# Will this change to a Trainium2 kernel pass its check?

The kernel runs 3 model parts in a row (gemma270, modernb, openelm) on the 8 cores of one Trainium2 chip. It is written with Tile and Bass and kept as a source tree under src/, which a build step joins into one file. The check builds it, runs it in the instruction-level simulator with the race detector on, and compares the outputs with a reference. The source before the change passes.

## The change

~~~diff
--- a/src/common/arena.py
+++ b/src/common/arena.py
@@ -1,3 +1,4 @@
+from math import prod
 from concourse import mybir
 F32, BF16 = mybir.dt.float32, mybir.dt.bfloat16
 WIDTH = {F32: 4, BF16: 2}
@@ -34,11 +35,15 @@
         nc.alloc_sbuf_tensor("slab", [P, self.base - nc.sbuf_base + total], mybir.dt.uint8)
         self.shelf = {name: Shelf(self, name) for name in MAP}
         self.bank = []
+        self.where = {}
         for size in PSUM:
             tensor = nc.alloc_psum_tensor(f"psum{len(self.bank)}", [P, 512 * size], F32)
+            self.where[tensor.name] = "psum", 2048 * len(self.bank), 2048 * size
             self.bank += [Bank(tensor, i) for i in range(size)]
     def at(self, name, shape, dtype, offset):
-        return self.nc.alloc_sbuf_tensor_at(name, list(shape), dtype, offset=offset)
+        tensor = self.nc.alloc_sbuf_tensor_at(name, list(shape), dtype, offset=offset)
+        self.where[tensor.name] = "sbuf", offset, prod(shape[1:]) * WIDTH[dtype]
+        return tensor
 class Bank:
     def __init__(self, psum, i):
         self.psum, self.first = psum, 512 * i
--- /dev/null
+++ b/src/common/flow.py
@@ -0,0 +1,128 @@
+import numpy as np
+from src.common.arena import WIDTH
+QUEUES = {"tensor": "pe", "scalar": "act", "vector": "dve", "gpsimd": "pool"}
+LANES = list(QUEUES.values())
+class Op:
+    def __init__(self, lane, at, engine, method, args, kwargs):
+        self.lane, self.at, self.engine, self.method, self.args, self.kwargs = lane, at, engine, method, args, kwargs
+        self.waits, self.marked, self.value, self.tensors, self.known = [], False, 0, {}, None
+class Queue:
+    def __init__(self, flow, lane, engine):
+        self.flow, self.lane, self.engine = flow, lane, engine
+    def __getattr__(self, method):
+        return lambda *args, **kwargs: self.flow.add(self.lane, self.engine, method, args, kwargs)
+class Recorder:
+    def __init__(self, flow, nc):
+        self.nc = nc
+        for queue, lane in QUEUES.items():
+            setattr(self, queue, Queue(flow, lane, getattr(nc, queue)))
+    def __getattr__(self, name):
+        return getattr(self.nc, name)
+class Memory:
+    def __init__(self):
+        self.writer = {}
+        self.reader = {}
+        self.bank = {}
+    def words(self, table, key):
+        if key not in table:
+            table[key] = np.full((4, 512), -1, np.int32)
+        return table[key]
+class Flow:
+    def __init__(self, k, name):
+        self.k, self.name = k, name
+        self.ops, self.order, self.memory = [], {lane: [] for lane in LANES}, Memory()
+        self.known = {lane: dict.fromkeys(LANES, -1) for lane in LANES}
+    def __enter__(self):
+        assert not self.k.flow, "a flow is open"
+        self.nc, self.k.flow = Recorder(self, self.k.nc), self
+        return self
+    def __exit__(self, *error):
+        self.k.flow = None
+        if not error[0]:
+            self.issue()
+    def place(self, ap):
+        where = self.k.arena.where.get(ap.tensor.name)
+        assert where, f"{ap.tensor.name} has no place in the arena"
+        space, base, size = where
+        width = WIDTH[ap.dtype]
+        row = size // width
+        (step, count), *dims = ap.ap
+        first, at = divmod(ap.offset, row)
+        last = first + (step // row) * (count - 1) if count > 1 else first
+        groups = list(range(first // 32, last // 32 + 1))
+        at = np.array([at])
+        for step, count in dims:
+            at = np.unique((at[:, None] + step * np.arange(count if step else 1)[None, :]).ravel())
+        words = (base + at * width) // 2
+        if space == "psum":
+            return groups, sorted({int(w) // 1024 for w in words})
+        if width == 4:
+            words = np.concatenate([words, words + 1])
+        return groups, {int(b): words[words // 512 == b] % 512 for b in np.unique(words // 512)}
+    def add(self, lane, engine, method, args, kwargs):
+        op = Op(lane, len(self.order[lane]), engine, method, args, kwargs)
+        number, memory = len(self.ops), self.memory
+        self.ops.append(op)
+        self.order[lane].append(op)
+        named = [(i == 0, a) for i, a in enumerate(args)] + [(n in ("out", "accum_out"), a) for n, a in kwargs.items()]
+        operands = [(out, a) for out, a in named if hasattr(a, "tensor") and hasattr(a, "ap")]
+        needs, placed = {}, []
+        for out, a in operands:
+            op.tensors[a.tensor.name] = a.tensor
+            groups, words = self.place(a)
+            placed.append((out, groups, words))
+            if isinstance(words, list):
+                for other in LANES:
+                    if other != lane:
+                        last = max(memory.bank.get((b, g, other), -1) for b in words for g in groups)
+                        needs[other] = max(needs.get(other, -1), last)
+                continue
+            for block, w in words.items():
+                found = set(np.unique(memory.words(memory.writer, block)[np.ix_(groups, w)]).tolist()) - {-1}
+                for other in (self.ops[n] for n in found):
+                    if other.lane != lane or (not out and lane != "pe"):
+                        needs[other.lane] = max(needs.get(other.lane, -1), other.at)
+                if out:
+                    for other in LANES:
+                        if other != lane and (block, other) in memory.reader:
+                            last = int(memory.reader[block, other][np.ix_(groups, w)].max())
+                            needs[other] = max(needs.get(other, -1), last)
+        self.wait(op, {other: at for other, at in needs.items() if at > self.known[lane][other]})
+        for out, groups, words in placed:
+            if isinstance(words, list):
+                memory.bank.update({(b, g, lane): op.at for b in words for g in groups})
+                continue
+            for block, w in words.items():
+                table = memory.words(memory.writer, block) if out else memory.words(memory.reader, (block, lane))
+                table[np.ix_(groups, w)] = number if out else op.at
+        return op
+    def wait(self, op, needs):
+        known = self.known[op.lane]
+        wanted = {other: self.order[other][at] for other, at in needs.items()}
+        for other, last in wanted.items():
+            if not any(o != other and w.known[other] >= last.at for o, w in wanted.items()):
+                last.marked = True
+                op.waits.append(last)
+        for last in wanted.values():
+            for lane in LANES:
+                known[lane] = max(known[lane], last.known[lane])
+        op.known = dict(known) | {op.lane: op.at}
+    def issue(self):
+        sems, table, last = self.k.lanes.next(), {}, {}
+        for op in self.ops:
+            last.update({(op.lane, name): op for name in op.tensors})
+        for op in last.values():
+            op.marked = True
+        for lane in LANES:
+            for i, op in enumerate(op for op in self.order[lane] if op.marked):
+                op.value = i + 1
+        with self.k.tc.tile_critical(name=self.name, done=table):
+            for op in self.ops:
+                for other in op.waits:
+                    op.engine.wait_ge(sems[other.lane], other.value)
+                inst = getattr(op.engine, op.method)(*op.args, **op.kwargs)
+                if op.marked:
+                    inst.then_inc(sems[op.lane], 1)
+            for (lane, name), op in last.items():
+                table.setdefault((sems[lane], op.value), []).append(op.tensors[name][:])
+
--- a/src/common/order.py
+++ b/src/common/order.py
@@ -12,13 +12,18 @@
         self.k, self.name, self.alone = k, name, alone
         self.count, self.seen, self.table = dict.fromkeys(LANES, 0), {}, {}
     def __enter__(self):
+        if self.k.flow:
+            return self
         self.sems = {"load": self.k.tc.alloc_semaphore(self.name)} if self.alone else self.k.lanes.next()
         self.guard = self.k.tc.tile_critical(name=self.name, done=self.table)
         self.guard.__enter__()
         return self
     def __exit__(self, *error):
-        return self.guard.__exit__(*error)
+        return None if self.k.flow else self.guard.__exit__(*error)
     def mark(self, lane, inst, by=1):
+        if self.k.flow:
+            assert lane != "load", "no loads in a flow"
+            return lane, 0
         inst.then_inc(self.sems[lane], by)
         self.count[lane] += by
         return lane, self.count[lane]
@@ -38,10 +43,14 @@
                 self.seen[id(engine), lane] = n
                 engine.wait_ge(self.sems[lane], n)
     def done(self, point, *tensors):
+        if self.k.flow:
+            return
         lane, n = point
         listed = {t[:].tensor.name: t[:] for t in tensors}
         self.table.setdefault((self.sems[lane], n), []).extend(listed.values())
     def ends(self, **lanes):
+        if self.k.flow:
+            return
         for lane in LANES:
             if self.count[lane]:
                 self.done((lane, self.count[lane]), *lanes.pop(lane, ()))
--- a/src/gemma/order.py
+++ b/src/gemma/order.py
@@ -1,6 +1,7 @@
 from functools import partial
 from src import ahead
 from src.common import consts, gains
+from src.common.flow import Flow
 from src.common.pulse import beat
 from src.gemma import attn, gate, kv, load, norm, proj, query
 from src.gemma.config import A, B, DOWN, ENTER, GROUPS, OUT
@@ -21,40 +22,52 @@
 def enter(k):
     pl, bank = k.g, k.arena.bank
     consts.build(k)
-    beat(k, 6, 5, 4)
-    for i, g in enumerate((pl.norm, pl.knorm, pl.qnorm)):
-        gains.turn(k, g, bank[(2, 5, 7)[i]])
-    load.enter(k, pl.tok[A])
-    beat(k, 6, 2, 4)
-    norm.gained(k, "g0", pl.tok[A], pl.norm[0])
-    norm.pre(k, "g0", pl.tok[A], (ENTER[A][2], 0))
-    beat(k, 6, 2, 4)
+    with Flow(k, "g_enter"):
+        beat(k, 6, 5, 4)
+        for i, g in enumerate((pl.norm, pl.knorm, pl.qnorm)):
+            gains.turn(k, g, bank[(2, 5, 7)[i]])
+        load.enter(k, pl.tok[A])
+        beat(k, 6, 2, 4)
+        norm.gained(k, "g0", pl.tok[A], pl.norm[0])
+        norm.pre(k, "g0", pl.tok[A], (ENTER[A][2], 0))
+        beat(k, 6, 2, 4)
     load.mask(k)
 def layer(k, l):
-    nc, pl, w = k.nc, k.g, k.gw[l]
+    pl, w = k.g, k.gw[l]
     a, b = (pl.tok[g] for g in GROUPS)
     if l == 0:
-        kv.project(k, l, a, w)
-        load.angles(k, a)
-        load.enter(k, b)
-        send_kv(k, l, a)
-        norm.gained(k, "g0", b, pl.norm[0])
-        norm.pre(k, "g0", b, (ENTER[B][2], 0))
+        with Flow(k, "g0_keys"):
+            kv.project(k, l, a, w)
+            load.angles(k, a)
+            load.enter(k, b)
+            kv.turn(k, l, a)
+        send(k, l, a)
+    with Flow(k, f"g{l}_ask"):
+        norm.gained(k, f"g{l}", b, pl.norm[l])
+        norm.pre(k, f"g{l}", b, ((ENTER[B][2], 0), DOWN[B][2])[l])
         query.project(k, l, a, w)
-    kv.project(k, l, b, w)
-    if l == 0:
-        load.angles(k, b)
-    send_kv(k, l, b)
-    query.project(k, l, b, w)
-    for t in (a, b):
-        query.roots(k, l, t)
-    k.stream.free(w.k, w.v, w.q)
+        kv.project(k, l, b, w)
+        if l == 0:
+            load.angles(k, b)
+        kv.turn(k, l, b)
+    send(k, l, b)
     k.stream.send(after=[b.ks, b.vs])
     if l == 0:
         ahead.masks(k)
-    attend(k, l, a, b, w)
-    k.stream.free(w.o)
+    with Flow(k, f"g{l}_attend"):
+        query.project(k, l, b, w)
+        for t in (a, b):
+            query.roots(k, l, t)
+        attend(k, l, a, b, w)
+    k.stream.free(w.k, w.v, w.q, w.o)
     k.stream.send()
+    with Flow(k, f"g{l}_gate"):
+        gated(k, l, a, b, w)
+    k.stream.free(w.gate, w.up, w.down)
+    if l == 0:
+        send(k, 1, a)
+def gated(k, l, a, b, w):
+    nc, pl = k.nc, k.g
     norm.post(k, f"g{l}_out", b, OUT[B], pl.norm[2 + l])
     norm.gained(k, f"g{l}_out", b, pl.norm[4 + l])
     gate.multiply(k, l, a, w, 0)
@@ -67,9 +80,6 @@
             gate.gelu(k, l, t, i)
             if t is b and i < 3:
                 gate.multiply(k, l, b, w, i + 1)
-    k.stream.free(w.gate, w.up)
-    if l == 1:
-        k.stream.send(1)
     nc.scalar.preload_act_table_set("natural_log_exp_and_others")
     proj.down(k, l, a, w)
     proj.down(k, l, b, w, range(2))
@@ -79,19 +89,14 @@
     else:
         hand.pick(k, a, 8, 32)
     proj.down(k, l, b, w, range(2, 5))
-    k.stream.free(w.down)
     if l == 0:
         norm.pre(k, "g1", a, DOWN[A][2])
     norm.post(k, f"g{l}_down", b, DOWN[B], pl.norm[6 + l])
     if l == 0:
         kv.project(k, 1, a, k.gw[1])
-        send_kv(k, 1, a)
-        norm.gained(k, "g1", b, pl.norm[1])
-        norm.pre(k, "g1", b, DOWN[B][2])
-        query.project(k, 1, a, k.gw[1])
-def send_kv(k, l, t):
+        kv.turn(k, 1, a)
+def send(k, l, t):
     pl = k.g
-    kv.turn(k, l, t)
     k.x.gather(
         f"g{l}{t.g.name}",
         (pl.keys[l][t.g][:].rearrange("p r e n -> p r (e n)"), t.ks[:].rearrange("p e n -> p (e n)"), "R p f -> S p R f", {}),
--- a/src/kernel.py
+++ b/src/kernel.py
@@ -8,7 +8,7 @@
 from src.openelm import plan as e_plan
 class Kernel:
     def __init__(self, tc, ins, outs):
-        self.tc, self.nc, self.ins, self.outs = tc, tc.nc, ins, outs
+        self.tc, self.ins, self.outs, self.flow = tc, ins, outs, None
         self.arena, self.lanes = Arena(tc.nc), Lanes(tc)
         self.stream = Stream(self)
         self.c, self.sq = consts.Consts(self), matrices.Matrices(self)
@@ -18,6 +18,9 @@
         self.m, self.mw = m_plan.Plan(self), m_plan.Weights(self)
         self.kpast = e_plan.past(self, "k_past")
         self.e, self.ew = e_plan.Plan(self), e_plan.Weights(self)
+    @property
+    def nc(self):
+        return self.flow.nc if self.flow else self.tc.nc
 def destinations(k):
     g, m, e = k.g, k.m, k.e
     kept = [t for l in range(2) for group in GROUPS for t in (g.keys[l][group], g.vals[l][group])]
~~~

## Review

The diff adds src/common/flow.py, whose issue() takes semaphores from k.lanes.next() and lists tensors in a done table, and inside a flow it makes enter, exit, done and ends in src/common/order.py do nothing and mark return count 0. What do Lanes.next(), the waits and the rest of src/common/order.py do with counts, engines and semaphores?

~~~text
$ cat -n src/common/order.py | sed -n '1,60p'
1	LANES = ("pe", "act", "dve", "pool", "load")
2	SETS = 2
3	class Lanes:
4	    def __init__(self, tc):
5	        self.sets = [{lane: tc.alloc_semaphore(f"s{i}_{lane}") for lane in LANES} for i in range(SETS)]
6	        self.turn = 0
7	    def next(self):
8	        self.turn += 1
9	        return self.sets[self.turn % SETS]
10	class Section:
11	    def __init__(self, k, name, alone=False):
12	        self.k, self.name, self.alone = k, name, alone
13	        self.count, self.seen, self.table = dict.fromkeys(LANES, 0), {}, {}
14	    def __enter__(self):
15	        self.sems = {"load": self.k.tc.alloc_semaphore(self.name)} if self.alone else self.k.lanes.next()
16	        self.guard = self.k.tc.tile_critical(name=self.name, done=self.table)
17	        self.guard.__enter__()
18	        return self
19	    def __exit__(self, *error):
20	        return self.guard.__exit__(*error)
21	    def mark(self, lane, inst, by=1):
22	        inst.then_inc(self.sems[lane], by)
23	        self.count[lane] += by
24	        return lane, self.count[lane]
25	    def pe(self, inst):
26	        return self.mark("pe", inst)
27	    def act(self, inst):
28	        return self.mark("act", inst)
29	    def dve(self, inst):
30	        return self.mark("dve", inst)
31	    def pool(self, inst):
32	        return self.mark("pool", inst)
33	    def load(self, inst):
34	        return self.mark("load", inst, 16)
35	    def wait(self, engine, *points):
36	        for lane, n in points:
37	            if self.seen.get((id(engine), lane), 0) < n:
38	                self.seen[id(engine), lane] = n
39	                engine.wait_ge(self.sems[lane], n)
40	    def done(self, point, *tensors):
41	        lane, n = point
42	        listed = {t[:].tensor.name: t[:] for t in tensors}
43	        self.table.setdefault((self.sems[lane], n), []).extend(listed.values())
44	    def ends(self, **lanes):
45	        for lane in LANES:
46	            if self.count[lane]:
47	                self.done((lane, self.count[lane]), *lanes.pop(lane, ()))
48	        assert not lanes, f"{self.name}: no marks on {list(lanes)}"
~~~

Lanes (lines 5-9) alternates two semaphore sets. In a flow mark returns count 0, and Section.wait (line 37) skips such a point because 0 < 0 is false, so inside a flow the waits between its instructions come from Flow. What does the old layer in src/gemma/order.py issue?

~~~text
$ cat -n src/gemma/order.py | sed -n '1,80p'
1	from functools import partial
2	from src import ahead
3	from src.common import consts, gains
4	from src.common.pulse import beat
5	from src.gemma import attn, gate, kv, load, norm, proj, query
6	from src.gemma.config import A, B, DOWN, ENTER, GROUPS, OUT
7	from src.modernb import enter as hand
8	def start(k):
9	    nc, pl = k.nc, k.g
10	    pid = nc.scalar.partition_id()
11	    load.small(k, nc.sync, pl.norm)
12	    load.small(k, nc.sync, pl.knorm, pl.qnorm)
13	    nc.scalar.preload_act_table_set("natural_log_exp_and_others")
14	    for t in pl.tok.values():
15	        load.rows(k, t, nc.scalar, pid)
16	        load.turns(k, t, nc.scalar, pid)
17	    k.stream.send(3)
18	    pid = nc.sync.partition_id()
19	    load.places(k, pid)
20	    return pid
21	def enter(k):
22	    pl, bank = k.g, k.arena.bank
23	    consts.build(k)
24	    beat(k, 6, 5, 4)
25	    for i, g in enumerate((pl.norm, pl.knorm, pl.qnorm)):
26	        gains.turn(k, g, bank[(2, 5, 7)[i]])
27	    load.enter(k, pl.tok[A])
28	    beat(k, 6, 2, 4)
29	    norm.gained(k, "g0", pl.tok[A], pl.norm[0])
30	    norm.pre(k, "g0", pl.tok[A], (ENTER[A][2], 0))
31	    beat(k, 6, 2, 4)
32	    load.mask(k)
33	def layer(k, l):
34	    nc, pl, w = k.nc, k.g, k.gw[l]
35	    a, b = (pl.tok[g] for g in GROUPS)
36	    if l == 0:
37	        kv.project(k, l, a, w)
38	        load.angles(k, a)
39	        load.enter(k, b)
40	        send_kv(k, l, a)
41	        norm.gained(k, "g0", b, pl.norm[0])
42	        norm.pre(k, "g0", b, (ENTER[B][2], 0))
43	        query.project(k, l, a, w)
44	    kv.project(k, l, b, w)
45	    if l == 0:
46	        load.angles(k, b)
47	    send_kv(k, l, b)
48	    query.project(k, l, b, w)
49	    for t in (a, b):
50	        query.roots(k, l, t)
51	    k.stream.free(w.k, w.v, w.q)
52	    k.stream.send(after=[b.ks, b.vs])
53	    if l == 0:
54	        ahead.masks(k)
55	    attend(k, l, a, b, w)
56	    k.stream.free(w.o)
57	    k.stream.send()
58	    norm.post(k, f"g{l}_out", b, OUT[B], pl.norm[2 + l])
59	    norm.gained(k, f"g{l}_out", b, pl.norm[4 + l])
60	    gate.multiply(k, l, a, w, 0)
61	    norm.pre(k, f"g{l}_out", b, OUT[B][2])
62	    gate.multiply(k, l, a, w, 1)
63	    nc.scalar.preload_act_table_set("gelu_apprx_tanh_and_others")
64	    gate.multiply(k, l, b, w, 0)
65	    for t in (a, b):
66	        for i in range(t.g.turns):
67	            gate.gelu(k, l, t, i)
68	            if t is b and i < 3:
69	                gate.multiply(k, l, b, w, i + 1)
70	    k.stream.free(w.gate, w.up)
71	    if l == 1:
72	        k.stream.send(1)
73	    nc.scalar.preload_act_table_set("natural_log_exp_and_others")
74	    proj.down(k, l, a, w)
75	    proj.down(k, l, b, w, range(2))
76	    norm.post(k, f"g{l}_down", a, DOWN[A], pl.norm[6 + l])
77	    if l == 0:
78	        norm.gained(k, "g1", a, pl.norm[1])
79	    else:
80	        hand.pick(k, a, 8, 32)
~~~

Lines 33-80 show free and send calls between phases; the change defers freeing gate and up past proj.down and drops k.stream.send(1) in layer 1. The gathers and the end of layer lie past line 80. What do send_kv, attend and the closing lines issue?

~~~text
$ cat -n src/gemma/order.py | sed -n '80,140p'
80	        hand.pick(k, a, 8, 32)
81	    proj.down(k, l, b, w, range(2, 5))
82	    k.stream.free(w.down)
83	    if l == 0:
84	        norm.pre(k, "g1", a, DOWN[A][2])
85	    norm.post(k, f"g{l}_down", b, DOWN[B], pl.norm[6 + l])
86	    if l == 0:
87	        kv.project(k, 1, a, k.gw[1])
88	        send_kv(k, 1, a)
89	        norm.gained(k, "g1", b, pl.norm[1])
90	        norm.pre(k, "g1", b, DOWN[B][2])
91	        query.project(k, 1, a, k.gw[1])
92	def send_kv(k, l, t):
93	    pl = k.g
94	    kv.turn(k, l, t)
95	    k.x.gather(
96	        f"g{l}{t.g.name}",
97	        (pl.keys[l][t.g][:].rearrange("p r e n -> p r (e n)"), t.ks[:].rearrange("p e n -> p (e n)"), "R p f -> S p R f", {}),
98	        (pl.vals[l][t.g][:], t.vs[:], "R (c p) f -> S (R p) c f", {"p": 16}),
99	    )
100	def attend(k, l, a, b, w):
101	    pl, of = k.g, {i: t for t in (a, b) for i in t.g.tiles}
102	    score, soft, mix = ({i: partial(f, k, l, of[i], i) for i in of} for f in (attn.score, attn.soft, attn.mix))
103	    scale, turn = ({i: partial(f, k, l, i) for i in of} for f in (attn.scale, attn.turn))
104	    score[0](), score[1](), soft[0](), soft[1]()
105	    scale[0](), turn[0](), scale[1](), turn[1](), mix[0](), mix[1]()
106	    score[2](), soft[2](), score[3](), soft[3]()
107	    scale[2](), turn[2](), score[4](), scale[3](), soft[4]()
108	    turn[3](), mix[2](), scale[4](), mix[3](), turn[4]()
109	    proj.out(k, l, a, w)
110	    mix[4]()
111	    norm.post(k, f"g{l}_out", a, OUT[A], pl.norm[2 + l])
112	    norm.gained(k, f"g{l}_out", a, pl.norm[4 + l])
113	    proj.out(k, l, b, w)
114	    norm.pre(k, f"g{l}_out", a, OUT[A][2])
~~~

The old layer calls stream.free and stream.send at lines 51-52, 56-57, 70-72 and 82 of src/gemma/order.py, and the diff moves or removes several. How does src/common/stream.py handle free, how many loads does each send issue, and what happens to loads left unsent?

~~~text
$ cat -n src/common/stream.py | sed -n '1,80p'
1	from src.common.arena import BF16
2	RING, PIECE, WINDOW = 8, 2560, 4
3	class Load:
4	    def __init__(self, tensor, dst, src, span):
5	        self.tensor, self.dst, self.src, self.span = tensor, dst, src, span
6	        count, parts = dst.shape[1:3]
7	        size = (span.stop - span.start) // count
8	        step, cut = max(1, PIECE // size), -(-size // PIECE)
9	        cuts = [slice(parts * i // cut, parts * (i + 1) // cut) for i in range(cut)]
10	        self.pieces = [(slice(i, min(i + step, count)), part) for i in range(0, count, step) for part in cuts]
11	class Stream:
12	    def __init__(self, k):
13	        self.k, self.shelf, self.loads, self.sent, self.piece, self.live = k, k.arena.shelf["ring"], [], 0, 0, {}
14	        self.sems = [k.tc.alloc_semaphore(f"stream{i}") for i in range(RING)]
15	    def plan(self, name, shape, src, rows=None, view=None):
16	        size = 2
17	        for n in shape[1:]:
18	            size *= n
19	        if self.shelf.at + size > self.shelf.end:
20	            self.shelf.reopen()
21	        first = self.shelf.at
22	        tensor = self.shelf.put(name, shape, BF16)
23	        self.loads.append(Load(tensor, view(tensor[:]) if view else tensor[:rows], src, range(first, self.shelf.at)))
24	        return tensor
25	    def ready(self, most, pieces):
26	        out = []
27	        for load in self.loads[self.sent : self.sent + (most or len(self.loads))]:
28	            held = [other for name, other in self.live.items() if name != load.tensor.name]
29	            if any(load.span.start < other.stop and other.start < load.span.stop for other in held):
30	                break
31	            self.live[load.tensor.name] = load.span
32	            while load.pieces and len(out) != pieces:
33	                out.append((load, load.pieces.pop(0)))
34	            if load.pieces:
35	                break
36	            self.sent += 1
37	        return out
38	    def send(self, most=None, after=(), pieces=None):
39	        nc, table, under_way = self.k.nc, {}, []
40	        todo = self.ready(most, pieces)
41	        if not todo:
42	            return
43	        with self.k.tc.tile_critical(name=f"stream{self.piece}", done=table):
44	            if after:
45	                nc.sync.clobber_nop([nc.sync.lower_ap(t[:]) for t in after])
46	            for load, piece in todo:
47	                if len(under_way) >= WINDOW:
48	                    nc.sync.wait_ge(*under_way[-WINDOW])
49	                sem = self.sems[self.piece % RING]
50	                under_way.append((sem, 16 * sum(sem is other for other, _ in under_way) + 16))
51	                nc.sync.dma_start(load.dst[:, *piece], load.src[:, *piece]).then_inc(sem, 16)
52	                table[under_way[-1]] = [load.tensor[:]]
53	                self.piece += 1
54	            table[under_way[0]].extend(t[:] for t in after)
55	    def hold(self, *tensors):
56	        sem, nc = self.sems[self.piece % RING], self.k.nc
57	        self.piece += 1
58	        with self.k.tc.tile_critical(name="hold", done={(sem, 1): [t[:] for t in tensors]}):
59	            nc.sync.keepalive_nop([nc.sync.lower_ap(t[:]) for t in tensors]).then_inc(sem, 1)
60	    def end(self):
61	        assert self.sent == len(self.loads), f"not loaded: {[load.tensor.name for load in self.loads[self.sent :]]}"
62	    def free(self, *tensors):
63	        for tensor in tensors:
64	            del self.live[tensor.name]
65	def packed(matrix, rows=128):
66	    return matrix.rearrange("(p c) n -> p c n", p=rows)
67	def blocks(matrix, rows=128):
68	    return matrix.rearrange("(c p) n -> p c n", p=rows)
69	def groups(matrix, each, rows=128):
70	    return matrix.rearrange("(c p e) n -> p c e n", p=rows, e=each)
71	def grouped(each):
72	    return lambda t: t.rearrange("p (c e) n -> p c e n", e=each)
~~~

Flow.place in the diff reads k.arena.where, filled in Arena.at and for PSUM with a base from len(self.bank). Which allocations in src/common/arena.py go through at, how are dtype and shape passed, and what do the map and Bank views look like?

~~~text
$ cat -n src/common/arena.py | sed -n '1,75p'
1	from concourse import mybir
2	F32, BF16 = mybir.dt.float32, mybir.dt.bfloat16
3	WIDTH = {F32: 4, BF16: 2}
4	P = 128
5	MAP = {
6	    "const": (0, 4 * 1024),
7	    "wire": (4 * 1024, 32 * 1024),
8	    "work": (36 * 1024, 44 * 1024),
9	    "side": (80 * 1024, 18 * 1024),
10	    "cache": (98 * 1024, 10 * 1024),
11	    "ring": (108 * 1024, 99 * 1024 + 512),
12	}
13	PSUM = (2, 2, 1, 1, 1, 1)
14	class Shelf:
15	    def __init__(self, arena, name):
16	        self.arena, self.name = arena, name
17	        first, size = MAP[name]
18	        self.first, self.at, self.end = arena.base + first, arena.base + first, arena.base + first + size
19	    def reopen(self):
20	        self.at = self.first
21	    def put(self, name, shape, dtype=BF16):
22	        size = WIDTH[dtype]
23	        for n in shape[1:]:
24	            size *= n
25	        here = self.at
26	        self.at = here + (size + 31) // 32 * 32
27	        assert self.at <= self.end, f"shelf {self.name} is full at {name}: {self.at - self.end} bytes over"
28	        return self.arena.at(name, shape, dtype, here)
29	class Arena:
30	    def __init__(self, nc):
31	        self.nc = nc
32	        total = max(first + size for first, size in MAP.values())
33	        self.base = (nc.sbuf_base + 63) // 64 * 64
34	        nc.alloc_sbuf_tensor("slab", [P, self.base - nc.sbuf_base + total], mybir.dt.uint8)
35	        self.shelf = {name: Shelf(self, name) for name in MAP}
36	        self.bank = []
37	        for size in PSUM:
38	            tensor = nc.alloc_psum_tensor(f"psum{len(self.bank)}", [P, 512 * size], F32)
39	            self.bank += [Bank(tensor, i) for i in range(size)]
40	    def at(self, name, shape, dtype, offset):
41	        return self.nc.alloc_sbuf_tensor_at(name, list(shape), dtype, offset=offset)
42	class Bank:
43	    def __init__(self, psum, i):
44	        self.psum, self.first = psum, 512 * i
45	    def __getitem__(self, _):
46	        return self.psum[:]
47	def wide(bank, dims, at=0):
48	    return cut(bank.psum[:, bank.first + at :], dims)
49	def half(bank, dims):
50	    return cut(bank.psum[:, bank.first : bank.first + 512].bitcast(BF16), dims)
51	def cut(ap, dims):
52	    size = 1
53	    for n in dims:
54	        size *= n
55	    ap = ap[:, :size]
56	    if len(dims) == 1:
57	        return ap
58	    names = "abcde"[: len(dims)]
59	    return ap.rearrange(f"p ({' '.join(names)}) -> p {' '.join(names)}", **dict(zip(names, dims)))
~~~

Stream.ready stops at the first load whose span meets a live one, so how far a send gets depends on the spans still live. Layer 0 has freed k, v, q and o by its second send in both versions. Open hazards: the dropped send(1), semaphore reuse, untracked operands, same-lane PSUM reads, whole-bank Bank views. Which lines over src/ send, free or end?

~~~text
$ grep -rnE 'stream\.(send|free|hold|end)\(|clobber_nop|keepalive_nop|\.sync\.|tile_critical|lanes\.next' src
src/modernb/order.py:17:    k.stream.send(after=[k.m.hand])
src/modernb/order.py:33:    k.stream.free(w.k, w.q, w.v)
src/modernb/order.py:34:    k.stream.send()
src/modernb/order.py:42:    k.stream.free(w.o)
src/modernb/order.py:43:    k.stream.send()
src/modernb/order.py:45:    k.stream.free(w.gate, w.up)
src/modernb/order.py:46:    k.stream.send(2)
src/modernb/order.py:48:    k.stream.free(w.down)
src/modernb/enter.py:13:                s.load(nc.sync.dma_start(dst[:, i, :32], k.ins[name][bass.ds(block * 64, 64), :]))
src/modernb/enter.py:16:        s.load(nc.sync.dma_start(pl.places[:, :ALL], keys[0:1, :].broadcast_to([128, ALL])))
src/modernb/enter.py:17:        s.load(nc.sync.dma_start(pl.places[:, ALL : 2 * ALL], ends[bass.ds(pid, 1), :].broadcast_to([128, ALL])))
src/modernb/enter.py:18:        s.load(nc.sync.dma_start(pl.places[:, 2 * ALL :], rows[:, :]))
src/gemma/order.py:17:    k.stream.send(3)
src/gemma/order.py:18:    pid = nc.sync.partition_id()
src/gemma/order.py:51:    k.stream.free(w.k, w.v, w.q)
src/gemma/order.py:52:    k.stream.send(after=[b.ks, b.vs])
src/gemma/order.py:56:    k.stream.free(w.o)
src/gemma/order.py:57:    k.stream.send()
src/gemma/order.py:70:    k.stream.free(w.gate, w.up)
src/gemma/order.py:72:        k.stream.send(1)
src/gemma/order.py:82:    k.stream.free(w.down)
src/gemma/load.py:29:        s.load(nc.sync.dma_start(pl.places[:, :256], keys[0:1, :].broadcast_to([128, 256])))
src/gemma/load.py:30:        s.load(nc.sync.dma_start(pl.places[:, 256:], own[bass.ds(pid, 1), :].rearrange("o p -> p o"), allow_slow_non_contiguous=True))
src/common/stream.py:43:        with self.k.tc.tile_critical(name=f"stream{self.piece}", done=table):
src/common/stream.py:45:                nc.sync.clobber_nop([nc.sync.lower_ap(t[:]) for t in after])
src/common/stream.py:48:                    nc.sync.wait_ge(*under_way[-WINDOW])
src/common/stream.py:51:                nc.sync.dma_start(load.dst[:, *piece], load.src[:, *piece]).then_inc(sem, 16)
src/common/stream.py:58:        with self.k.tc.tile_critical(name="hold", done={(sem, 1): [t[:] for t in tensors]}):
src/common/stream.py:59:            nc.sync.keepalive_nop([nc.sync.lower_ap(t[:]) for t in tensors]).then_inc(sem, 1)
src/common/order.py:15:        self.sems = {"load": self.k.tc.alloc_semaphore(self.name)} if self.alone else self.k.lanes.next()
src/common/order.py:16:        self.guard = self.k.tc.tile_critical(name=self.name, done=self.table)
src/common/matrices.py:11:        s.load(k.nc.sync.dma_start(k.sq.raw[:], k.nc.inline_tensor(tables.square(), name="t_square")[:, :]))
src/openelm/order.py:9:    k.stream.free(k.kpast)
src/openelm/order.py:10:    k.stream.send(after=[k.m.rows])
src/openelm/order.py:19:        nc.sync.dma_start(k.outs[1][64 * r : 64 * r + 64, :], k.m.y1[r, :, :])
src/openelm/order.py:23:    k.stream.hold(pl.every)
src/openelm/order.py:30:    k.stream.hold(pl.parts)
src/openelm/order.py:34:    k.stream.end()
src/openelm/order.py:39:        k.nc.sync.dma_start(dst, k.g.y0[r, g.first : g.first + g.n, :].rearrange("(i q) d -> i q d", q=2))
src/openelm/cache.py:9:        s.load(nc.sync.dma_start(pl.raw[:, 480 : 480 + OWN], pick[:, :]))
(43 lines in all)
~~~

No other send lies in src/gemma after line 72, and src/modernb/order.py line 17 sends as many loads as fit. The grep was cut at 40 of 43 lines. The dropped send(1) matters if a tile is read before line 17's send. What does src/modernb/order.py run ahead of that line, and does any read need an unsent weight?

~~~text
$ cat -n src/modernb/order.py | sed -n '1,50p'
1	from src import ahead
2	from src.common.pulse import beat
3	from src.gemma import rows
4	from src.gemma.config import GROUPS
5	from src.modernb import attn, enter, mlp, norm, out, qkv
6	from src.modernb.config import HALO, OWN
7	def layer(k):
8	    w = k.mw
9	    a, b = (k.g.tok[g] for g in GROUPS)
10	    enter.pick(k, b, 40, 32)
11	    enter.hand(k, 4)
12	    enter.receive(k)
13	    for tokens, bank in ((a, 5), (b, 6)):
14	        rows.turn(k, tokens, bank)
15	    ahead.constants(k)
16	    beat(k, 3, 30)
17	    k.stream.send(after=[k.m.hand])
18	    attn.clear(k)
19	    for n in (HALO, OWN):
20	        norm.stats(k, n)
21	    norm.center(k, HALO)
22	    beat(k, 3, 14)
23	    norm.center(k, OWN)
24	    norm.residual(k)
25	    beat(k, 3, 8)
26	    qkv.keys(k, w)
27	    qkv.queries(k, w)
28	    qkv.values(k, w, 0)
29	    attn.score(k)
30	    qkv.values(k, w, 1)
31	    for t in (a, b):
32	        k.x.gather("y0" + t.g.name, (k.g.y0[:, t.g.first : t.g.first + t.n, :], t.out[:], "R p f -> S R p f", {}))
33	    k.stream.free(w.k, w.q, w.v)
34	    k.stream.send()
35	    for i in range(3):
36	        attn.soft(k, i)
37	    beat(k, 0, 16)
38	    for i in range(3):
39	        attn.turn(k, i)
40	    attn.mix(k)
41	    out.project(k, w)
42	    k.stream.free(w.o)
43	    k.stream.send()
44	    mlp.gate(k, w)
45	    k.stream.free(w.gate, w.up)
46	    k.stream.send(2)
47	    mlp.down(k, w)
48	    k.stream.free(w.down)
~~~

Lines 17-27 show the full send ahead of qkv.keys, which closes the dropped send(1) as a missing load there. Still open: Flow.add sees only top-level AP operands, treats only the first positional and out/accum_out as writes, and gives no wait to a same-lane read of a PSUM bank. Which vector, scalar and gpsimd instructions does src/gemma issue, with what operands?

~~~text
$ grep -rnE '(vector|scalar|gpsimd|engine|[^a-z]e)\.[a-z_]+\(' src/gemma
src/gemma/proj.py:22:            s.act(nc.scalar.activation(t.sq[:], y, ACT.Square))
src/gemma/norm.py:11:        s.act(nc.scalar.activation(t.sq[:], t.x[:], ACT.Square))
src/gemma/norm.py:12:        s.dve(nc.vector.tensor_tensor(t.y[:], t.x[:], gain.unsqueeze(2).broadcast_to([128, CH, t.n]), ALU.mult))
src/gemma/norm.py:21:        s.wait(nc.vector, s.dve(nc.vector.tensor_tensor(t.y[:], y, t.rs[:].unsqueeze(1).broadcast_to([128, CH, n]), ALU.mult)))
src/gemma/norm.py:23:            last = nc.vector.scalar_tensor_tensor(t.x[:, ch, :], t.y[:, ch, :], gain[:, ch : ch + 1], t.x[:, ch, :], ALU.mult, ALU.add)
src/gemma/norm.py:32:        s.dve(nc.vector.tensor_tensor(t.h[:], t.y[:], t.rs[:].unsqueeze(1).broadcast_to([128, CH, n]), ALU.mult))
src/gemma/query.py:20:            gained = s.act(nc.scalar.activation(t.qg[:, e], pq, ACT.Copy, scale=pl.qnorm.cols[:, e, l : l + 1]))
src/gemma/query.py:21:            s.act(nc.scalar.activation(t.qsq[:, e].rearrange("p b h a -> p h b a"), pq.rearrange("p h (b a) -> p h b a", a=32), ACT.Square))
src/gemma/query.py:23:            s.dve(nc.vector.tensor_tensor(t.qt[:, e], t.qg[:, e], t.cos[:].unsqueeze(1).broadcast_to([128, HEADS, n]), ALU.mult))
src/gemma/query.py:25:            turned = s.dve(nc.vector.tensor_tensor(t.qu[:, e], t.qg[:, 1 - e], t.sin[:, e, :].unsqueeze(1).broadcast_to([128, HEADS, n]), ALU.mult))
src/gemma/query.py:29:            s.dve(nc.vector.tensor_tensor(t.q[:, e].rearrange("p b h a -> p h b a"), *split, ALU.add))
src/gemma/kv.py:20:        s.act(nc.scalar.activation(t.ksq[:], pk, ACT.Square))
src/gemma/kv.py:22:            s.act(nc.scalar.activation(t.kg[:, e, :], pk[:, e, :], ACT.Copy, scale=pl.knorm.cols[:, e, l : l + 1]))
src/gemma/kv.py:24:        s.act(nc.scalar.activation(t.vs[:], pv, ACT.Copy))
src/gemma/kv.py:31:        s.dve(nc.vector.tensor_tensor(t.kt[:], t.kg[:], t.cos[:].unsqueeze(1).broadcast_to([128, HALVES, n]), ALU.mult))
src/gemma/kv.py:33:            turned = s.dve(nc.vector.tensor_tensor(t.ku[:, e, :], t.kg[:, 1 - e, :], t.sin[:, e, :], ALU.mult))
src/gemma/kv.py:35:        turned = s.dve(nc.vector.tensor_tensor(t.kt[:], t.kt[:], t.ku[:], ALU.add))
src/gemma/kv.py:37:        s.dve(nc.vector.tensor_tensor(t.ks[:], t.kt[:], t.rk[:].unsqueeze(1).broadcast_to([128, HALVES, n]), ALU.mult))
src/gemma/order.py:10:    pid = nc.scalar.partition_id()
src/gemma/order.py:13:    nc.scalar.preload_act_table_set("natural_log_exp_and_others")
src/gemma/order.py:63:    nc.scalar.preload_act_table_set("gelu_apprx_tanh_and_others")
src/gemma/order.py:73:    nc.scalar.preload_act_table_set("natural_log_exp_and_others")
src/gemma/attn.py:33:            topped = s.dve(nc.vector.tensor_reduce(best, part, AX.X, ALU.max))
src/gemma/attn.py:36:            s.wait(nc.vector, s.dve(nc.vector.tensor_tensor(top, top, rest, ALU.max)))
src/gemma/attn.py:37:        s.wait(nc.scalar, s.dve(nc.vector.scalar_tensor_tensor(floor, top, -1.0, rq, ALU.mult, ALU.mult)))
src/gemma/attn.py:39:            s.act(nc.scalar.activation(p[:, 1024 * i : min(n, 1024 * i + 1024)], part, ACT.Exp, bias=floor, scale=rq, accum_out=stat[:, 3 + i : 4 + i]))
src/gemma/attn.py:46:            s.wait(nc.vector, s.dve(nc.vector.tensor_tensor(total, total, rest, ALU.add)))
src/gemma/attn.py:47:        s.wait(nc.vector, s.dve(nc.vector.reciprocal(inv, total)))
src/gemma/attn.py:48:        s.dve(nc.vector.tensor_scalar(diag[:], c.ident(), inv, None, ALU.mult))
src/gemma/attn.py:66:                copied.append(s.act(nc.scalar.activation(dst, out, ACT.Copy)))
src/gemma/attn.py:69:                copied.append(s.dve(nc.vector.tensor_copy(dst, out)))
src/gemma/attn.py:84:        s.dve(nc.vector.tensor_copy(t.mix[:, :, :, 32 * own : 32 * own + 32], out))
src/gemma/rows.py:7:        s.wait(nc.tensor, s.dve(nc.vector.tensor_copy(t.h[:], t.x[:])))
src/gemma/rows.py:12:        s.dve(nc.vector.tensor_copy(t.out[:].rearrange("p (d c) -> p d c", c=CH), flat.rearrange("p c d -> p d c")))
src/gemma/gate.py:23:        s.wait(nc.vector, s.act(nc.scalar.activation(gel[:], wide(bg, [tiles, n]), ACT.Gelu_apprx_tanh)))
src/gemma/gate.py:24:        s.dve(nc.vector.tensor_tensor(t.hid[:, tiles * i : tiles * i + tiles, :], gel[:], wide(bu, [tiles, n]), ALU.mult))
src/gemma/load.py:35:        s.pool(nc.gpsimd.tensor_scalar(pl.causal[:], pl.places[:, :256], pl.places[:, 256:], tables.FLOOR, ALU.is_gt, ALU.mult))
src/gemma/load.py:45:        s.dve(nc.vector.tensor_copy(t.x[:].rearrange("p c (i q) -> p c i q", q=2), flat.rearrange("p c q i -> p c i q")))
src/gemma/load.py:57:        nc.vector.tensor_copy(paired[0], cos)
src/gemma/load.py:58:        nc.vector.tensor_copy(paired[2], sin)
(41 lines in all)
~~~

Each src/gemma compute instruction printed passes its operands as top-level arguments with the output first. attn.py line 39 is the one with accum_out, which Flow.add lists as a write. The grep was cut at 40 of 41 lines. Next is the semaphore and done rule behind Flow.issue: where does the material on tile_critical say how done is used?

~~~text
$ grep -rnE 'tile_critical|done=|same engine|own write|in-order|pipelin' docs
(library or docs, not printed)
~~~

Those lines did not show the rule itself; docs/SKILL.md line 168 sends the reader to the critical-section part of programming-models/02-tile.md. Flow merges layer 0's phases into long sections. What does that page say on sections and done?

~~~text
$ grep -rnE 'critical|done' docs/trainium-docs/programming-models/02-tile.md
(library or docs, not printed)
~~~

The grep pointed to lines 118-160 of the Tile page: the body is raw Bass, between whose instructions Tile adds no waits, not even within one engine, and a value listed in done is counted anew in each section, which lets several sections use one semaphore. Flow gives no same-lane wait for PSUM and lists last operands per lane. What exact conditions do lines 118-160 put on counts and shared semaphores?

~~~text
$ cat -n docs/trainium-docs/programming-models/02-tile.md | sed -n '116,176p'
(library or docs, not printed)
~~~

Lines 147-171 show that, for a semaphore listed in done=, a constant wait_ge of the body is raised by what the semaphore had counted when the section began, and an increment of it made by this core does not happen before the section ahead has made its full count; when matmuls from different PE row tiles target the same PSUM bank, their order is left to the kernel. Flow marks each lane's last operand use, so shared sets are ordered. Open: same-lane PSUM reads and PE row tiles. Which src/ lines tile the PE or compute with possible PSUM outputs?

~~~text
$ grep -rnE 'tile_position|tile_size|ACT\.(Ln|Exp|Rsqrt|Sqrt)|(activation|tensor_[a-z]+|memset|reciprocal)\((wide|half|bank|ps|out|dst|y|p|pq|pk|part)[^a-z]' src
src/modernb/attn.py:27:            s.act(nc.scalar.activation(p[:, j, :], ps[:, j, :], ACT.Exp, bias=low[:, j : j + 1], scale=0.125, accum_out=total[:, j : j + 1]))
src/gemma/attn.py:39:            s.act(nc.scalar.activation(p[:, 1024 * i : min(n, 1024 * i + 1024)], part, ACT.Exp, bias=floor, scale=rq, accum_out=stat[:, 3 + i : 4 + i]))
src/gemma/attn.py:66:                copied.append(s.act(nc.scalar.activation(dst, out, ACT.Copy)))
src/gemma/attn.py:69:                copied.append(s.dve(nc.vector.tensor_copy(dst, out)))
src/common/matrices.py:17:            s.pool(nc.gpsimd.tensor_copy(dst[:], m.raw[:, P * i : P * i + P]))
src/common/norms.py:7:    logged = s.act(nc.scalar.activation(out, total, ACT.Ln, bias=eps))
src/common/norms.py:9:    return s.act(nc.scalar.activation(out, out, ACT.Exp, scale=-0.5))
src/common/norms.py:25:        last = nc.vector.scalar_tensor_tensor(out[:, c, :], x[:, c, :], gain[:, c : c + 1], rs, ALU.mult, ALU.mult)
src/openelm/mlp.py:59:                    copied = nc.vector.tensor_copy(dst, turned[:, own : own + len(chunks), :].rearrange("p c d -> p d c"))
src/openelm/attn.py:33:        s.act(nc.scalar.activation(pl.p[:], pl.soft[:], ACT.Exp))
src/openelm/qkv.py:80:                    nc.vector.tensor_copy(dst, src)
~~~

The grep over src/ shows no tile_position or tile_size, which leaves no row-tiled matmul named that way; src/common/norms.py lines 7-9 compute into out and read it again on scalar, where Flow adds the own-lane wait if out is in SBUF, which is likely. Does the changed kernel pass the check with the whole sections recorded and ordered by Flow?

## Verdict

1. The change records Gemma phases in a Flow and derives waits from operand bytes; before, Section points (src/common/order.py 21-39) gave those within a section, and the done table (40-48) listed what later sections depend on. Inside a flow points are 0, and line 37 skips them.
2. SBUF accesses: place uses offsets kept by Arena.at, so aliases count. A reader waits for the last writer, own lane included except pe; a writer waits for other lanes' writers and readers. Groups of 32 partitions only add waits. Pruning a wait needs knowledge that the kept one carries.
3. PSUM: any other lane's access to a bank and group is waited for. A same-lane read gets no wait. The printed outputs show no such case, but norms.py lines 7-9 do not say where out lies, so this stays open at low weight.
4. Semaphores: sets alternate (order.py 5-9). For a semaphore listed in done=, Tile raises a constant wait_ge of the body by what had been counted when the section began, and lets this core's increments of it happen only after the section ahead has made its full count. Each lane's last use of each tensor is marked and listed, so the largest value is reached.
5. Stream: the layer 0 send after attend sees k, v, q and o freed as before. The dropped send(1) is replaced by the full send at src/modernb/order.py 17, ahead of qkv.keys at 26. ready() refuses spans that meet live ones.
6. Gathers stay outside flows after kv.turn and before attend.
7. Open: undisplayed helpers that touch tensors outside the arena, and beat. The greatest risk is step 3 with these; it likely comes out harmless.

Forecast: passes.

## The check

~~~text
tile_stack_gemma270_modernb_openelm.py: 43 modules, 1962 lines
Relative error of output 0 in the simulator: 5.856e-03
Relative error of output 1 in the simulator: 6.640e-03
Relative error of output 2 in the simulator: 7.022e-03
1 passed
~~~

## What the pass rests on

The changed kernel passes with relative errors of 5.856e-03, 6.640e-03 and 7.022e-03. src/common/norms.py lines 7-9 have scalar read what scalar just wrote, and in Flow.add one condition adds a lane's wait for its own writer. Does the material on the race detector say that two instructions of one engine count as unordered without a wait?

~~~text
$ grep -rnE '[Ss]ame[- ]engine|RaceCondition|race detector' docs/trainium-docs
(library or docs, not printed)
~~~

The vector page, line 325, warns that the drain after a DVE operation leaves a read of its result by the next DVE operation unsafe. On trn2, in the default relaxed mode and without a semaphore between the two, stale values were measured for a [P,1] tensor_reduce statistic used as the next operation's per-partition scalar and for a copy (tensor_copy) that reads the last part of a tile which the operation before it wrote. 04-gpsimd-engine.md, line 145, says that the detector reports the unwaited pair of successive Pool instructions of which the second reads partitions that a different core of that engine wrote in the first. Flow's own-lane wait is the matching guard. What does the check report once that guard alone is gone?

In a flow, Section.mark returns count 0, so Section.wait adds nothing, and the own-lane part of the condition in Flow.add is what makes an engine wait for its own earlier write in SBUF before it reads it. In src/common/norms.py scalar writes out with Ln at line 7 and reads out with Exp at line 9. With the condition cut to other lanes, such pairs keep engine order alone, and the race detector should report the read as unordered with the write.

~~~diff
--- a/src/common/flow.py
+++ b/src/common/flow.py
@@ -80,7 +80,7 @@
             for block, w in words.items():
                 found = set(np.unique(memory.words(memory.writer, block)[np.ix_(groups, w)]).tolist()) - {-1}
                 for other in (self.ops[n] for n in found):
-                    if other.lane != lane or (not out and lane != "pe"):
+                    if other.lane != lane:
                         needs[other.lane] = max(needs.get(other.lane, -1), other.at)
                 if out:
                     for other in LANES:
~~~

The build should complete and the simulator should stop with a RaceCondition, likely a data race between two instructions of one engine, scalar or vector, on an SBUF tile written and then read inside a Gemma flow.

~~~text
tile_stack_gemma270_modernb_openelm.py: 43 modules, 1962 lines
E   concourse.bass_interp.WorkerRaceCondition: Worker process crashed during simulation: 1 (exit code 1), 2 (exit code 1), 3 (exit code 1), 4 (exit code 1), 5 (exit code 1), 6 (exit code 1), 7 (exit code 1), 8 (exit code 1)
E   Worker 1 raised bass_rust.RaceCondition: Single-core race (core 0)
E   READ(timed_kernel/g_x_a_144) without proper synchronization with prior op WRITE(timed_kernel/g_x_a_144) which is DVE instruction #4, but this READ is only synchronized with DVE instructions through #0.
E   Prior Instruction I-458 : DVE TensorCopy wait:S[s0_pe]>=4 out=[dt.float32@timed_kernel/g_x_a_144_set:[[320, 128], [1, 320]]] in=[dt.bfloat16@psum0_set:[[2048, 128], [64, 5], [1, 32], [32, 2]]]  update:S[s0_dve]++1 layer=timed_kernel
E   Current Instruction I-463 : DVE TensorTensor out=[dt.float32@timed_kernel/g_y_a_142_set:[[320, 128], [1, 320]]] in=[dt.float32@timed_kernel/g_x_a_144_set:[[320, 128], [1, 320]], dt.float32@timed_kernel/g_norm_cols_177_set:[[40, 128], [8, 5], [0, 64]]] op=AluOpType.mult  update:S[s0_dve]++1 layer=timed_kernel
E   Prior WRITE AP: PhysicalAccessPattern(ap=[[320, 128], [1, 320]], offset=0, dtype=dt.float32, dynamic_ap_info=None, memref='timed_kernel/g_x_a_144', memsetref='timed_kernel/g_x_a_144_set', shape_register=None, bass_ap=None)
E   Current READ AP: PhysicalAccessPattern(ap=[[320, 128], [1, 320]], offset=0, dtype=dt.float32, dynamic_ap_info=None, memref='timed_kernel/g_x_a_144', memsetref='timed_kernel/g_x_a_144_set', shape_register=None, bass_ap=None)
E   Shadow view of prior WRITE:84
E   Shadow view of current READ:84
E   Prior Instruction Traceback:
E     File "test_sim_stack_gemma270_modernb_openelm.py", line 1161, in test_tile_stack_gemma270_modernb_openelm
E       _rtest()
E     File "test_sim_stack_gemma270_modernb_openelm.py", line 867, in test_tile_stack_gemma270_modernb_openelm
E       _ret = tile_stack_gemma270_modernb_openelm_kernel(tc, ins, outs)
E     File "src/main.py:12, in tile_stack_gemma270_modernb_openelm_kernel
E       schedule__run(tc, ins, outs)
E     File "src/schedule.py:13, in schedule__run
E       gemma_order__enter(k)
E     File "src/gemma/order.py:25, in gemma_order__enter
E       with common_flow__Flow(k, "g_enter"):
E     File "src/common/flow.py:42, in __exit__
E       self.issue()
E     File "src/common/flow.py:123, in issue
E       inst = getattr(op.engine, op.method)(*op.args, **op.kwargs)
E   Current Instruction Traceback:
E     File "test_sim_stack_gemma270_modernb_openelm.py", line 1161, in test_tile_stack_gemma270_modernb_openelm
E       _rtest()
E     File "test_sim_stack_gemma270_modernb_openelm.py", line 867, in test_tile_stack_gemma270_modernb_openelm
E       _ret = tile_stack_gemma270_modernb_openelm_kernel(tc, ins, outs)
E     File "src/main.py:12, in tile_stack_gemma270_modernb_openelm_kernel
E       schedule__run(tc, ins, outs)
E     File "src/schedule.py:13, in schedule__run
E       gemma_order__enter(k)
E     File "src/gemma/order.py:25, in gemma_order__enter
E       with common_flow__Flow(k, "g_enter"):
E     File "src/common/flow.py:42, in __exit__
E       self.issue()
E     File "src/common/flow.py:123, in issue
E       inst = getattr(op.engine, op.method)(*op.args, **op.kwargs)
E   caused by RuntimeError: in instruction I-463: OpDebugInfo(OpDebugInfoData { op_name: None, tensorizer_id: None, filename: Some("tile_stack_gemma270_modernb_openelm.py"), lineno: Some(871), bass_funcname: Some("common_flow__Flow.issue"), kernel_name: Some("test_tile_stack_gemma270_modernb_openelm:timed_kernel"), 
E   (The other workers' errors are in this exception's `raised`, and on stderr.)
1 failed
~~~

## Why

The flow g_enter in src/gemma/order.py joins load.enter and norm.gained in one tile_critical body. The Tile page (02-tile.md, line 118) says that Tile adds no waits between the instructions of such a body, even on one engine. Section.mark returns count 0 there, so Section.wait adds none either, and Flow.add in src/common/flow.py has to. With its own-lane condition cut, the run ended in RaceCondition: DVE TensorTensor I-463 read g_x_a_144, written by DVE TensorCopy I-458, while synchronized with DVE only through #0. The change as given passed. The runs do not isolate the waits between lanes, the PSUM rule, the semaphore sets or the moved sends. To carry away: a DVE read of an SBUF tile after a DVE write raced in a flow without own-lane waits, while the source before the change and the change with those waits passed.

Read before the verdict: src/common/order.py:1-60, src/gemma/order.py:1-80, src/gemma/order.py:80-140, src/common/stream.py:1-80, src/common/arena.py:1-75, src/modernb/order.py:1-50, docs/trainium-docs/programming-models/02-tile.md:116-176.
